# Will this change to a Trainium2 kernel pass its check?

The kernel runs 3 model parts in a row (beit, qwen317, starcoder3) on the 8 cores of one Trainium2 chip. It is written with Tile and Bass and kept as a source tree under src/, which a build step joins into one file. The check builds it, runs it in the instruction-level simulator with the race detector on, and compares the outputs with a reference. The source before the change passes.

## The change

~~~diff
--- a/src/qwen317/attention.py
+++ b/src/qwen317/attention.py
@@ -4,6 +4,7 @@
 from src.common.matmul import accumulate, flip
 from src.common.softmax import peak, weigh
 from src.common.stream import landed
+from src.common.warm import warm
 from src.qwen317.plan import part
 def score(k, at, m, turned):
     nc, s, t = k.nc, k.s, k.t
@@ -31,7 +32,7 @@
             last = nc.tensor.transpose(bank[:, i:i + 128], t.qp[:, 2 * m + e, r * 128:r * 128 + 128], t.ident[:])
     last.then_inc(s.pn, 1)
     by_act(k, t.qpts[:, m, :256 * b], bank[:, :256 * b], (s.pn, n + 1), s.fn[n % 4])
-    nc.tensor.wait_ge(s.fn[(n + 1) % 4], (n + 1) // 4)
+    warm(k, n + 1, 3)
     nc.tensor.wait_ge(s.fn[n % 4], n // 4 + 1)
     for e in range(2):
         for r in range(b):
--- a/src/qwen317/plan.py
+++ b/src/qwen317/plan.py
@@ -15,7 +15,7 @@
            ("qp", [128, 4, 256], BF), ("qpts", [128, 2, 512], BF), ("qmix", [128, 2, 256], BF)),
     *stack(A + 62_720, 0, 3, ("qcg", [128, 2, 3, 128], F32), ("qsg", [128, 2, 3, 128], F32), ("qcs", [128, 2, 2, 64], BF), ("qg", [128, 2, 128], BF)),
     *stack(A + 62_720, 5, 9, ("qrows", [33, 3072], BF)),
-    *stack(A + 42_752, 2, 3, ("qz", [128, 256, 8], BF)),
+    *stack(6_400, 2, 3, ("qz", [128, 256, 8], BF)),
     *stack(A + 42_752, 4, 5, ("qhall", [128, 256, 16], BF)),
     *stack(A + 50_944, 2, 5, ("qhs", [128, 32, 16], BF), ("qzs", [128, 32, 8], BF)),
     *stack(A + 52_480, 2, 6, ("qx", [128, 32, 16], F32)),
--- a/src/schedule.py
+++ b/src/schedule.py
@@ -132,22 +132,25 @@
     at = q_qkv.product(k, at, 0, 8)
     at = q_qkv.rotate(k, at, 0)
     at = b_mlp.down(k, at, 1, 3, turned, 2)
-    n = at.n
-    at = q_qkv.turn(k, at, 0)
-    at = q_attn.score(k, at, 0, n)
-    at = q_qkv.product(k, at, 1, 8)
-    at = q_qkv.rotate(k, at, 1)
-    at = q_attn.mix(k, at, 0, u)
-    for eng in (nc.scalar, nc.vector):
-        for x in (5, 6):
-            eng.wait_ge(s.sent[x], 16)
-    at = q_attn.project(k, at, 0, at.n - 1, 10)
-    n = at.n
-    at = q_qkv.turn(k, at, 1)
-    at = q_attn.score(k, at, 1, n)
-    warm(k, at.n, 3)
-    at = q_attn.mix(k, at, 1, u + 2)
-    at = q_attn.project(k, at, 1, at.n - 1, 11)
+    warm(k, at.n, 4)
+    for m in range(2):
+        n = at.n
+        if m == 1:
+            at = q_qkv.product(k, at, 1, 8)
+            at = q_qkv.rotate(k, at, 1)
+            warm(k, at.n, 8)
+            n = at.n
+        at = q_qkv.turn(k, at, m)
+        warm(k, at.n, 3)
+        at = q_attn.score(k, at, m, n)
+        warm(k, at.n, 6)
+        at = q_attn.mix(k, at, m, u + 2 * m)
+        warm(k, at.n, 2)
+        if m == 0:
+            for eng in (nc.scalar, nc.vector):
+                for x in (5, 6):
+                    eng.wait_ge(s.sent[x], 16)
+        at = q_attn.project(k, at, m, at.n - 1, 10 + m)
     done, n = (s.pw, 2 * at.w), at.n
     at = b_mlp.up(k, at, 2, 4)
     at = q_tok.enter_sum(k, at, 0, 10)
~~~

## Review

The change moves tile qz from A + 42_752 to 6_400 and rewrites the schedule with warm calls. How do score, mix and project in attention.py use semaphores and banks?

~~~text
$ cat -n src/qwen317/attention.py | sed -n '1,80p'
1	from src.common import exchange
2	from src.common.arena import narrow, narrow16, wide
3	from src.common.evac import by_act, by_dve
4	from src.common.matmul import accumulate, flip
5	from src.common.softmax import peak, weigh
6	from src.common.stream import landed
7	from src.qwen317.plan import part
8	def score(k, at, m, turned):
9	    nc, s, t = k.nc, k.s, k.t
10	    wd = (m + 1) * 128
11	    nc.tensor.wait_ge(s.fn[turned % 4], turned // 4 + 1)
12	    nc.tensor.wait_ge(s.cp, 6)
13	    for e in range(2):
14	        w = at.w + e
15	        nc.tensor.wait_ge(s.fw[w % 2], 2 * (w // 2))
16	        nc.tensor.matmul(wide(k, w)[:, :wd], t.qkt[:, e, m * 128:wd], t.qkt[:, 2, :wd], start=True, stop=False)
17	        nc.tensor.matmul(wide(k, w)[:, m * 128:wd], t.ident[:], t.mask[:], start=False, stop=True).then_inc(s.pw, 2)
18	    for e in range(2):
19	        peak(k, at.soft + e, at.w + e, wd, t.qp[:, 2 * m + e, :wd])
20	    for e in range(2):
21	        weigh(k, at.soft + e, at.w + e, t.qp[:, 2 * m + e, :wd])
22	    return at._replace(w=at.w + 2, soft=at.soft + 2)
23	def mix(k, at, m, u):
24	    nc, s, t, n, b = k.nc, k.s, k.t, at.n, m + 1
25	    bank = narrow16(k, n)
26	    nc.tensor.wait_ge(s.fn[n % 4], n // 4)
27	    nc.tensor.wait_ge(s.sp, u + 2)
28	    for e in range(2):
29	        for r in range(b):
30	            i = (e * b + r) * 128
31	            last = nc.tensor.transpose(bank[:, i:i + 128], t.qp[:, 2 * m + e, r * 128:r * 128 + 128], t.ident[:])
32	    last.then_inc(s.pn, 1)
33	    by_act(k, t.qpts[:, m, :256 * b], bank[:, :256 * b], (s.pn, n + 1), s.fn[n % 4])
34	    nc.tensor.wait_ge(s.fn[(n + 1) % 4], (n + 1) // 4)
35	    nc.tensor.wait_ge(s.fn[n % 4], n // 4 + 1)
36	    for e in range(2):
37	        for r in range(b):
38	            i = (e * b + r) * 128
39	            last = nc.tensor.matmul(narrow(k, n + 1)[:, e * 128:e * 128 + 128], t.qval[:, r, :], t.qpts[:, m, i:i + 128], start=r == 0, stop=r == m)
40	    last.then_inc(s.pn, 1)
41	    by_act(k, t.qmix[:, m, :], narrow(k, n + 1)[:, :256], (s.pn, n + 2), s.fn[(n + 1) % 4])
42	    return at._replace(n=n + 2)
43	def project(k, at, m, mixed, x):
44	    nc, s, t = k.nc, k.s, k.t
45	    landed(k, nc.tensor, "qo_w")
46	    nc.tensor.wait_ge(s.fn[mixed % 4], mixed // 4 + 1)
47	    for i in range(2):
48	        w = at.w + i
49	        nc.tensor.wait_ge(s.fw[w % 2], 2 * (w // 2))
50	        for h in range(2):
51	            cols, half = slice(1024 * i + 512 * h, 1024 * i + 512 * h + 512), slice(512 * h, 512 * h + 512)
52	            accumulate(k, wide(k, w)[:, half], lambda e: t.qmix[:, m, e * 128:e * 128 + 128], lambda e: t.qo_w[:, e, cols], 2).then_inc(s.pw, 1)
53	            (by_act if h else by_dve)(k, part(k, m)[:, cols], wide(k, w)[:, half], (s.pw, 2 * w + 1 + h), s.fw[w % 2])
54	    send(k, x, m, (at.w, at.w + 1))
55	    return at._replace(w=at.w + 2)
56	def send(k, x, m, ends):
57	    for w in ends:
58	        k.nc.gpsimd.wait_ge(k.s.fw[w % 2], 2 * (w // 2) + 2)
59	    exchange.scatter(k, x, k.t.qgot[:, m:m + 1, :], part(k, m)[:].unsqueeze(1))
~~~

What order of steps does schedule.py set around the changed lines?

~~~text
$ cat -n src/schedule.py | sed -n '60,139p'
60	    qwen.small(k, nc.gpsimd)
61	    nc.gpsimd.dma_start(t.srow[:], k.ins["starcoder3_b_up"][:].unsqueeze(0)).then_inc(s.vec2, 16)
62	    k.pid = nc.sync.partition_id()
63	    stream.issue(k, beit.loads(k, 1))
64	    stream.issue(k, qwen.loads(k, 0))
65	    stream.issue(k, beit.mlp_loads(k))
66	    for part in (1, 2, 3):
67	        stream.issue(k, qwen.loads(k, part), 2)
68	def beit_front(k):
69	    nc, s, t = k.nc, k.s, k.t
70	    at, turned = b_qkv.run(k, At())
71	    b_qkv.vectors(k)
72	    tables.vectors(k)
73	    at = b_res.start(k, at)
74	    nc.gpsimd.wait_ge(s.pn, at.n)
75	    exchange.grant(k, 0)
76	    nc.gpsimd.wait_ge(s.credit[0], 16)
77	    b_attn.ready(k, turned)
78	    return b_attn.run(k, at, (3, 4, 0, 1, 2), {3: (0, (3,)), 4: (1, (4,)), 2: (2, (0, 1, 2))}, {})
79	def beit_handover(k, at):
80	    nc, s, t = k.nc, k.s, k.t
81	    last, rest, made, w, g = (3, 4), (0, 1, 2), [], t.qqkv_w, qwen.vec(k, "qwen317_g_a")
82	    for eng in (nc.scalar, nc.vector):
83	        eng.wait_ge(s.cd, 13)
84	        landed(k, eng, "qwq", "qwk", "qwv")
85	    scale(k, w, g, 8)
86	    at = b_mlp.enter_sum(k, at, (0, 1), last)
87	    warm(k, at.n, 2)
88	    at = b_mlp.enter_center(k, at, last)
89	    warm(k, at.n, 2)
90	    at = b_mlp.enter_finish(k, at, 3, last)
91	    merge(k, w, 8, range(3))
92	    warm(k, at.n, 3)
93	    at = b_mlp.enter_sum(k, at, (2,), rest)
94	    warm(k, at.n, 3)
95	    nc.tensor.wait_ge(s.vec2, b_qkv.VEC2)
96	    at = b_mlp.enter_center(k, at, rest)
97	    warm(k, at.n, 2)
98	    made.append(at.n)
99	    at = b_mlp.up(k, at, 3, 3)
100	    at = b_mlp.enter_finish(k, at, 4, rest)
101	    b_mlp.activate(k, 0, made[0])
102	    made.append(at.n)
103	    at = b_mlp.up(k, at, 4, 3)
104	    b_mlp.activate(k, 1, made[1])
105	    for i, m in enumerate(last):
106	        at = mlp_down(k, at, m, i, made[i], i)
107	        b_mlp.send(k, 5 + i, (m,), (at.w - 1,))
108	    merge(k, w, 8, range(3, 8))
109	    tables.build(k)
110	    y = t.by[:, 48:, :]
111	    norm.table(k)
112	    warm(k, at.n, 4)
113	    at = b_mlp.leave(k, at, (5, 6), last)
114	    at = norm.rms_sum(k, at, y)
115	    warm(k, at.n, 4)
116	    at = q_tok.arrive(k, at, 8, y)
117	    for m in (0, 1):
118	        made.append(at.n)
119	        at = b_mlp.up(k, at, m, 4)
120	        b_mlp.activate(k, 2 + m, made[2 + m])
121	    at = mlp_down(k, at, 0, 2, made[2], 2)
122	    norm.table(k)
123	    n = at.n
124	    return b_mlp.turn(k, at, 3, made[3]), n
125	def mlp_down(k, at, m, i, made, sent):
126	    n = at.n
127	    at = b_mlp.turn(k, at, i, made)
128	    return b_mlp.down(k, at, m, i, n, sent)
129	def qwen_attention(k, at, turned):
130	    nc, s, t = k.nc, k.s, k.t
131	    u, before = at.soft, at.n - 1
132	    at = q_qkv.product(k, at, 0, 8)
133	    at = q_qkv.rotate(k, at, 0)
134	    at = b_mlp.down(k, at, 1, 3, turned, 2)
135	    n = at.n
136	    at = q_qkv.turn(k, at, 0)
137	    at = q_attn.score(k, at, 0, n)
138	    at = q_qkv.product(k, at, 1, 8)
139	    at = q_qkv.rotate(k, at, 1)
~~~

Which lines in src define or call warm, and which name qz?

~~~text
$ grep -rnE '\bwarm\b|\bqz\b' src
src/qwen317/tokens.py:9:    exchange.gather(k, x, spread(t.qz[:]), t.qzs[:].rearrange("p (m t) c -> p m (t c)", t=16))
src/qwen317/plan.py:18:    *stack(A + 42_752, 2, 3, ("qz", [128, 256, 8], BF)),
src/qwen317/qkv.py:10:    accumulate(k, wide(k, w)[:, :512], lambda j: t.qz[:, m * 128:m * 128 + 128, j], lambda j: t.qqkv_w[:, j, :], 8).then_inc(s.pw, 2)
src/schedule.py:9:from src.common.warm import warm
src/schedule.py:56:    warm(k, 0, 20)
src/schedule.py:87:    warm(k, at.n, 2)
src/schedule.py:89:    warm(k, at.n, 2)
src/schedule.py:92:    warm(k, at.n, 3)
src/schedule.py:94:    warm(k, at.n, 3)
src/schedule.py:97:    warm(k, at.n, 2)
src/schedule.py:112:    warm(k, at.n, 4)
src/schedule.py:115:    warm(k, at.n, 4)
src/schedule.py:148:    warm(k, at.n, 3)
src/schedule.py:154:    warm(k, at.n, 2)
src/schedule.py:161:    warm(k, at.n, 2)
src/schedule.py:192:        warm(k, at.n, 5)
src/schedule.py:195:        warm(k, at.n, 3)
src/schedule.py:197:        warm(k, at.n, 3)
src/common/warm.py:2:def warm(k, n, count):
src/beit/attention.py:8:from src.common.warm import warm
src/beit/attention.py:54:    warm(k, at.n, 9)
src/beit/attention.py:71:            warm(k, last, 2 - 3 * i)
src/beit/qkv.py:8:from src.common.warm import warm
src/beit/qkv.py:25:            warm(k, at.n + done, 2)
~~~

qz is written by the gather at line 9 of src/qwen317/tokens.py and read by the product at line 10 of src/qwen317/qkv.py. What does warm wait on, which bank does it write, and does it increment anything?

~~~text
$ cat -n src/common/warm.py | sed -n '1,40p'
1	from src.common.arena import narrow
2	def warm(k, n, count):
3	    nc, s = k.nc, k.s
4	    nc.tensor.wait_ge(s.fn[n % 4], n // 4)
5	    for _ in range(count):
6	        nc.tensor.matmul(narrow(k, n), k.t.ident[:], k.t.zeros[:], start=True, stop=True)
~~~

warm waits for fn of its bank at n // 4 and increments nothing, so the new calls add that wait and matmuls whose moving operand is the tile zeros. Which counts do product, rotate and turn wait on and raise?

~~~text
$ cat -n src/qwen317/qkv.py | sed -n '1,80p'
1	from src.common.arena import narrow16, wide
2	from src.common.evac import by_act
3	from src.common.matmul import accumulate, flip
4	from src.common.types import AF, OP
5	def product(k, at, m, x):
6	    nc, s, t, w = k.nc, k.s, k.t, at.w
7	    nc.tensor.wait_ge(s.got[x], 16)
8	    nc.tensor.wait_ge(s.gd, 8)
9	    nc.tensor.wait_ge(s.fw[w % 2], 2 * (w // 2))
10	    accumulate(k, wide(k, w)[:, :512], lambda j: t.qz[:, m * 128:m * 128 + 128, j], lambda j: t.qqkv_w[:, j, :], 8).then_inc(s.pw, 2)
11	    nc.scalar.wait_ge(s.pw, 2 * w + 2)
12	    nc.scalar.copy(t.qn[:, m].rearrange("t h d -> t (h d)"), wide(k, w)[:, :384]).then_inc(s.ra, 1)
13	    nc.scalar.copy(t.qval[:, m, :], wide(k, w)[:, 384:512]).then_inc(s.fw[w % 2], 2)
14	    return at._replace(w=w + 1)
15	def rotate(k, at, m):
16	    nc, s, t = k.nc, k.s, k.t
17	    qk, v, sw, ms, rd, ra = t.qn[:, m], t.qv[:, m], t.qsw[:, m], t.qms[:, m], 3 * m, 4 * m + 1
18	    nc.scalar.wait_ge(s.ra, ra)
19	    for h in range(3):
20	        last = nc.scalar.activation(t.qjunk[:, m, h], qk[:, h], AF.Square, accum_out=ms[:, h:h + 1])
21	    last.then_inc(s.ra, 1)
22	    nc.scalar.wait_ge(s.ra, ra + 1)
23	    nc.scalar.activation(ms, ms, AF.Ln, bias=t.eps[:, 0:1], scale=1.0 / 128).then_inc(s.ra, 1)
24	    nc.scalar.wait_ge(s.ra, ra + 2)
25	    nc.scalar.activation(ms, ms, AF.Exp, scale=-0.5).then_inc(s.ra, 1)
26	    nc.vector.wait_ge(s.ra, ra)
27	    nc.vector.wait_ge(s.cd, 14)
28	    nc.vector.tensor_tensor(sw[:, :, :64], qk[:, :, 64:], t.qsg[:, m, :, :64], op=OP.mult)
29	    nc.vector.tensor_tensor(sw[:, :, 64:], qk[:, :, :64], t.qsg[:, m, :, 64:], op=OP.mult)
30	    nc.vector.tensor_tensor(v, qk, t.qcg[:, m], op=OP.mult).then_inc(s.rd, 1)
31	    nc.vector.wait_ge(s.rd, rd + 1)
32	    nc.vector.tensor_tensor(v, v, sw, op=OP.add).then_inc(s.rd, 1)
33	    nc.vector.wait_ge(s.rd, rd + 2)
34	    nc.vector.wait_ge(s.ra, ra + 3)
35	    nc.vector.tensor_tensor(t.qrot[:, m, :].rearrange("t (h d) -> t h d", h=3), v, ms.unsqueeze(2).to_broadcast([128, 3, 128]), op=OP.mult).then_inc(s.rd, 1)
36	    return at
37	def turn(k, at, m):
38	    n = at.n
39	    k.nc.tensor.wait_ge(k.s.rd, 3 * m + 3)
40	    flip(k, n, k.t.qrot[:, m, :], 3)
41	    by_act(k, k.t.qkt[:, :, m * 128:m * 128 + 128], narrow16(k, n)[:, :384].rearrange("p (h q) -> p h q", h=3), (k.s.pn, n + 1), k.s.fn[n % 4])
42	    return at._replace(n=n + 1)
~~~

When is the gather into qz issued, and what does its issuing queue wait for?

~~~text
$ cat -n src/qwen317/tokens.py | sed -n '1,60p'
1	from src.common import exchange, norm
2	from src.common.matmul import fold
3	from src.common.types import OP
4	from src.qwen317.plan import vec
5	def arrive(k, at, x, y):
6	    nc, s, t = k.nc, k.s, k.t
7	    at = norm.rms_finish(k, at, y, None, 1024, 0, t.qzs[:])
8	    nc.gpsimd.wait_ge(s.nd, at.dve)
9	    exchange.gather(k, x, spread(t.qz[:]), t.qzs[:].rearrange("p (m t) c -> p m (t c)", t=16))
10	    nc.vector.tensor_copy(t.qx[:].rearrange("p t (h j) -> p t h j", h=2), y.unsqueeze(2).to_broadcast([128, 32, 2, 8])).then_inc(s.nd, 1)
11	    return at._replace(dve=at.dve + 1)
12	def enter_sum(k, at, m, x):
13	    nc, s, t, n = k.nc, k.s, k.t, at.n
14	    own = slice(16 * m, 16 * m + 16)
15	    nc.tensor.wait_ge(s.got[x], 16)
16	    sums = fold(k, n, [t.qgot[:, m, :]], 16)
17	    nc.vector.wait_ge(s.nd, at.dve)
18	    nc.vector.wait_ge(s.pn, n + 1)
19	    nc.vector.tensor_tensor(t.qx[:, own, :], t.qx[:, own, :], sums, op=OP.add).then_inc(s.fn[n % 4], 1)
20	    nc.vector.wait_ge(s.fn[n % 4], n // 4 + 1)
21	    return norm.rms_sum(k, at._replace(n=n + 1), t.qx[:, own, :])
22	def enter_finish(k, at, m, x):
23	    nc, s, t = k.nc, k.s, k.t
24	    own = slice(16 * m, 16 * m + 16)
25	    at = norm.rms_finish(k, at, t.qx[:, own, :], vec(k, "qwen317_g_m"), 2048, 0, t.qhs[:, own, :])
26	    nc.gpsimd.wait_ge(s.nd, at.dve)
27	    exchange.gather(k, x, spread(t.qhall[:])[:, m:m + 1], t.qhs[:, own, :].rearrange("p (m t) c -> p m (t c)", t=16))
28	    return at
29	def leave(k, at, m, x_in):
30	    nc, s, t, n = k.nc, k.s, k.t, at.n
31	    own = slice(16 * m, 16 * m + 16)
32	    nc.tensor.wait_ge(s.got[x_in], 16)
33	    sums = fold(k, n, [t.qgot[:, m, :]], 16)
34	    nc.vector.wait_ge(s.pn, n + 1)
35	    nc.vector.tensor_tensor(t.qy[:, own, :], t.qx[:, own, :], sums, op=OP.add).then_inc(s.fn[n % 4], 1)
36	    nc.vector.wait_ge(s.fn[n % 4], n // 4 + 1)
37	    return at._replace(n=n + 1)
38	def spread(hall):
39	    return hall.rearrange("p (m r t) c -> p m r (t c)", r=8, t=16)
~~~

Which arena bases and phase rules govern the offset 6_400 and the phases 2 to 3?

~~~text
$ cat -n src/common/arena.py | sed -n '1,80p'
1	from types import SimpleNamespace
2	from src.common.types import BF, F32
3	SBUF = 212_640
4	FIXED, BEIT_W, ACTS, QWEN_W = 0, 18_432, 43_008, 113_664
5	def stack(offset, born, dies, *items):
6	    rows = []
7	    for name, shape, dtype in items:
8	        size = 4 if dtype is F32 else 2
9	        for d in shape[1:]:
10	            size *= d
11	        rows.append((name, shape, dtype, offset, -(-size // 32) * 32, born, dies))
12	        offset += -(-size // 32) * 32
13	    return rows
14	def check(rows):
15	    for i, (name, _, _, at, size, born, dies) in enumerate(rows):
16	        assert at + size <= SBUF, (name, at + size)
17	        for other, _, _, at2, size2, born2, dies2 in rows[:i]:
18	            assert name != other and (at + size <= at2 or at2 + size2 <= at or dies < born2 or dies2 < born), (name, other)
19	def place(nc, base, rows):
20	    check(rows)
21	    return SimpleNamespace(**{name: nc.alloc_sbuf_tensor_at(name, shape, dtype, offset=base + at) for name, shape, dtype, at, *_ in rows})
22	def wide(k, w):
23	    return k.psum[:, w % 2 * 1024:w % 2 * 1024 + 1024]
24	def narrow(k, n):
25	    b = 4 + n % 4
26	    return k.psum[:, b * 512:b * 512 + 512]
27	def narrow16(k, n):
28	    return narrow(k, n).bitcast(BF)
~~~

Which tiles are placed by stack in all of src, and at which offsets and phases?

~~~text
$ grep -rnE 'stack\(|^ +\("[a-z0-9_]+", \[' src
src/starcoder3/plan.py:7:    *stack(14_848, 0, 9, ("srow", [1, 768], BF)),
src/starcoder3/plan.py:8:    *stack(6_144, 0, 9, ("pick", [33, 32], BF)),
src/starcoder3/plan.py:9:    *stack(Q, 4, 7, ("sup0_w", [128, 16, 768], BF)),
src/starcoder3/plan.py:10:    *stack(arena.BEIT_W + 12_288, 5, 7, ("sup1_w", [128, 8, 768], BF)),
src/starcoder3/plan.py:11:    *stack(Q + 36_864, 6, 7, ("sdown_w", [128, 6, 3072], BF)),
src/starcoder3/plan.py:12:    *stack(A + 10_240, 5, 6, ("shall0", [128, 128, 24], BF)),
src/starcoder3/plan.py:13:    *stack(A + 24_576, 5, 7, ("shall1", [128, 128, 24], BF)),
src/starcoder3/plan.py:14:    *stack(A + 37_376, 5, 7, ("sx", [128, 32, 24], F32), ("shs", [128, 32, 24], BF)),
src/starcoder3/plan.py:15:    *stack(Q + 86_016, 6, 7, ("shr", [128, 2, 768], BF)),
src/starcoder3/plan.py:16:    *stack(A, 7, 7, ("spart", [128, 2, 3072], BF), ("shidt", [128, 2, 768], BF)),
src/starcoder3/plan.py:17:    *stack(A + 42_752, 7, 7, ("srows", [16, 6, 1024], BF)),
src/starcoder3/plan.py:18:    *stack(Q + 73_728, 7, 7, ("sgot", [128, 2, 3072], BF)),
src/starcoder3/plan.py:19:    *stack(arena.BEIT_W, 7, 7, *((f"sout{i}", [128, 1024], BF) for i in range(6))),
src/qwen317/plan.py:9:    *stack(4_096, 0, 9, ("qvec", [128, 80], BF), ("qvecf", [128, 80], F32), ("qms", [128, 2, 3], F32), ("qy", [128, 32, 16], BF)),
src/qwen317/plan.py:10:    *stack(arena.QWEN_W, 0, 3, ("qqkv_w", [128, 16, 512], BF), ("qo_w", [128, 2, 2048], BF)),
src/qwen317/plan.py:11:    *stack(arena.QWEN_W + 24_576, 0, 5, ("qgu_w", [128, 2, 16, 768], BF)),
src/qwen317/plan.py:12:    *stack(arena.QWEN_W + 73_728, 4, 5, ("qdown_w", [128, 6, 2048], BF)),
src/qwen317/plan.py:13:    *stack(arena.QWEN_W + 73_728, 2, 3, ("qn", [128, 2, 3, 128], F32), ("qsw", [128, 2, 3, 128], F32), ("qrot", [128, 2, 384], BF),
src/qwen317/plan.py:14:           ("qjunk", [128, 2, 3, 128], BF), ("qv", [128, 2, 3, 128], F32), ("qkt", [128, 3, 256], BF), ("qval", [128, 2, 128], BF),
src/qwen317/plan.py:15:           ("qp", [128, 4, 256], BF), ("qpts", [128, 2, 512], BF), ("qmix", [128, 2, 256], BF)),
src/qwen317/plan.py:16:    *stack(A + 62_720, 0, 3, ("qcg", [128, 2, 3, 128], F32), ("qsg", [128, 2, 3, 128], F32), ("qcs", [128, 2, 2, 64], BF), ("qg", [128, 2, 128], BF)),
src/qwen317/plan.py:17:    *stack(A + 62_720, 5, 9, ("qrows", [33, 3072], BF)),
src/qwen317/plan.py:18:    *stack(A + 42_752, 2, 3, ("qz", [128, 256, 8], BF)),
src/qwen317/plan.py:19:    *stack(A + 42_752, 4, 5, ("qhall", [128, 256, 16], BF)),
src/qwen317/plan.py:20:    *stack(A + 50_944, 2, 5, ("qhs", [128, 32, 16], BF), ("qzs", [128, 32, 8], BF)),
src/qwen317/plan.py:21:    *stack(A + 52_480, 2, 6, ("qx", [128, 32, 16], F32)),
src/qwen317/plan.py:22:    *stack(A + 16_384, 3, 6, ("qgot", [128, 2, 2048], BF)),
src/qwen317/plan.py:23:    *stack(A + 30_720, 3, 6, ("qpart0", [128, 2048], BF)),
src/qwen317/plan.py:24:    *stack(A + 6_144, 3, 6, ("qpart1", [128, 2048], BF)),
src/qwen317/plan.py:25:    *stack(arena.BEIT_W, 5, 5, ("qact", [128, 2, 768], F32), ("qhr", [128, 2, 768], BF), ("qhidt", [128, 2, 768], BF)),
src/common/arena.py:5:def stack(offset, born, dies, *items):
src/common/consts.py:3:ROWS = stack(
src/common/consts.py:5:    ("ones", [128, 128], F32), ("one", [1, 128], BF), ("eps", [128, 2], F32),
src/common/consts.py:6:) + stack(13_824, 0, 9, ("zeros", [128, 512], BF))
src/beit/plan.py:8:    *stack(1_920, 0, 9, ("bvec", [128, 64], BF), ("bvecf", [128, 64], F32), ("lsbo", [128, 8], F32), ("lsbd", [128, 8], F32),
src/beit/plan.py:9:           ("mx", [128, 4], F32), ("rs", [128, 4], F32), ("nsum", [128, 48], F32), ("nrstd", [128, 48], F32),
src/beit/plan.py:10:           ("bst", [128, 2, 2, 6], F32), ("bmv", [128, 5, 2], F32), ("brs", [128, 5], F32), ("brow", [1, 512], BF)),
src/beit/plan.py:11:    *stack(arena.BEIT_W, 0, 1, ("bqkv_w", [128, 3, 8, 128], BF), ("bo_w", [128, 1024], BF)),
src/beit/plan.py:12:    *stack(arena.BEIT_W + 8_192, 0, 4, ("bup_w", [128, 8, 512], BF), ("bdown_w", [128, 4, 1024], BF)),
src/beit/plan.py:13:    *stack(arena.ACTS, 0, 0, ("bx", [128, 5, 1024], BF), ("bh0", [128, 8, 640], BF), ("bxn", [128, 2, 1024], BF)),
(56 lines in all)
~~~

What do the rest of qwen_attention and the functions after it hold, lines 140 to 215 of schedule.py?

~~~text
$ cat -n src/schedule.py | sed -n '140,215p'
140	    at = q_attn.mix(k, at, 0, u)
141	    for eng in (nc.scalar, nc.vector):
142	        for x in (5, 6):
143	            eng.wait_ge(s.sent[x], 16)
144	    at = q_attn.project(k, at, 0, at.n - 1, 10)
145	    n = at.n
146	    at = q_qkv.turn(k, at, 1)
147	    at = q_attn.score(k, at, 1, n)
148	    warm(k, at.n, 3)
149	    at = q_attn.mix(k, at, 1, u + 2)
150	    at = q_attn.project(k, at, 1, at.n - 1, 11)
151	    done, n = (s.pw, 2 * at.w), at.n
152	    at = b_mlp.up(k, at, 2, 4)
153	    at = q_tok.enter_sum(k, at, 0, 10)
154	    warm(k, at.n, 2)
155	    at = q_tok.enter_finish(k, at, 0, 13)
156	    b_mlp.activate(k, 4, n, before)
157	    at = mlp_down(k, at, 2, 4, n, 2)
158	    b_mlp.send(k, 12, (0, 1, 2), [at.w - 1])
159	    norm.table(k)
160	    at = q_tok.enter_sum(k, at, 1, 11)
161	    warm(k, at.n, 2)
162	    at = q_tok.enter_finish(k, at, 1, 14)
163	    at = b_mlp.leave(k, at, (12,), (0, 1, 2))
164	    at = rows(k, at, t.by[:], t.brows[:], (s.nd, at.dve), (by_act, by_act))
165	    return at, done, (at.n - 2, at.n - 1)
166	def qwen_mlp(k, at, attention_done, y0):
167	    nc, s, t = k.nc, k.s, k.t
168	    nc.sync.wait_ge(*attention_done)
169	    stream.issue(k, qwen.loads(k, 4, (s.got[14], 16)))
170	    stream.issue(k, star.loads(k, 0, ()))
171	    stream.issue(k, star.loads(k, 1, ()))
172	    nc.gpsimd.wait_ge(s.got[14], 16)
173	    publish(k, 19, k.y[0], t.brows[:], y0)
174	    ups = []
175	    for m in range(2):
176	        w = at.w
177	        for i in range(2):
178	            for h in range(2):
179	                q_mlp.block(k, w + i, w, m, i, h, 13 + m)
180	        at = at._replace(w=w + 2)
181	        ups.append(w + 1)
182	    for part in (2, 3):
183	        stream.issue(k, star.loads(k, part, ((s.pw, 2 * at.w), (s.got[18], 16))))
184	    nc.gpsimd.wait_ge(s.sent[12], 16)
185	    for m in range(2):
186	        at = q_mlp.down(k, at, m, ups[m], 10 + m)
187	        q_attn.send(k, 15 + m, m, (at.w - 2, at.w - 1))
188	    nc.gpsimd.wait_ge(s.pw, 2 * at.w)
189	    exchange.grant(k, 1)
190	    norm.table(k)
191	    for m in range(2):
192	        warm(k, at.n, 5)
193	        n = at.n
194	        at = s_tok.arrive_sum(k, q_tok.leave(k, at, m, 15 + m), m, n)
195	        warm(k, at.n, 3)
196	        at = s_tok.arrive_center(k, at, m)
197	        warm(k, at.n, 3)
198	        at = s_tok.arrive_finish(k, at, m, 17 + m)
199	    at = rows(k, at, t.qy[:], t.qrows[:32, :2048], (s.fn[n % 4], n // 4 + 1), (by_act, by_act))
200	    for n in (at.n - 4, at.n - 3):
201	        nc.scalar.wait_ge(s.fn[n % 4], n // 4 + 1)
202	    nc.scalar.copy(t.qrows[:32, 2048:], t.qrows[:32, :1024]).then_inc(s.res2, 1)
203	    return at, range(at.n - 4, at.n)
204	def publish(k, x, y, out, ends):
205	    for n in ends:
206	        k.nc.gpsimd.wait_ge(k.s.fn[n % 4], n // 4 + 1)
207	    exchange.gather_rows(k, x, y[:, :].rearrange("(m r p) f -> m r p f", p=16, r=8), out)
208	def star_mlp(k, at, y1):
209	    nc, s, t = k.nc, k.s, k.t
210	    w = at.w
211	    for m in range(2):
212	        for h in range(2):
213	            s_mlp.block(k, w + m, m, h, 17 + m)
214	    at = at._replace(w=w + 2)
215	    for eng in (nc.scalar, nc.vector):
~~~

The list is cut at 40 of 56 lines, so it may not show every tile near 6_400. Which constants lie at what offsets?

~~~text
$ cat -n src/common/consts.py | sed -n '1,40p'
1	from src.common.arena import stack
2	from src.common.types import AX, BF, F32, OP
3	ROWS = stack(
4	    0, 0, 9, ("ident", [128, 128], BF), ("flip", [128, 128], BF), ("mask", [128, 128], BF), ("sel", [128, 16], BF),
5	    ("ones", [128, 128], F32), ("one", [1, 128], BF), ("eps", [128, 2], F32),
6	) + stack(13_824, 0, 9, ("zeros", [128, 512], BF))
7	def build(k):
8	    nc, s, t = k.nc, k.s, k.t
9	    for i, (m, value, pattern, base, op, fill) in enumerate((
10	        (t.ident, 1.0, [[-1, 128]], 0, OP.is_equal, 0.0),
11	        (t.flip, 1.0, [[1, 128]], -127, OP.is_equal, 0.0),
12	        (t.mask, 0.0, [[-1, 128]], 0, OP.is_ge, -1e30),
13	    )):
14	        nc.gpsimd.memset(m[:], value).then_inc(s.cp, 1)
15	        nc.gpsimd.wait_ge(s.cp, 2 * i + 1)
16	        nc.gpsimd.affine_select(
17	            out=m[:], in_=m[:], pattern=pattern, base=base, channel_multiplier=1, compare_op=op, fill=fill,
18	        ).then_inc(s.cp, 1)
19	    for e in range(2):
20	        nc.vector.memset(t.bqkt[64 - 64 * e:128 - 64 * e, e, :], 0.0)
21	    nc.vector.memset(t.pick[32:33, :], 1.0)
22	    nc.vector.memset(t.zeros[:], 0.0).then_inc(s.cd, 1)
23	    nc.vector.memset(t.ones[:], 1.0).then_inc(s.cd, 1)
24	    nc.vector.memset(t.one[:], 1.0).then_inc(s.cd, 1)
25	    nc.vector.memset(t.eps[:, 0:1], 1e-6).then_inc(s.cd, 1)
26	    nc.vector.memset(t.eps[:, 1:2], 1e-5).then_inc(s.cd, 1)
27	    nc.vector.wait_ge(s.cp, 2)
28	    with nc.allow_low_precision("each sum is of one 1 and seven 0"):
29	        nc.vector.tensor_copy(t.pick[:32, :], t.ident[:32, :32])
30	        nc.vector.tensor_reduce(t.sel[:], t.ident[:].rearrange("k (r p) -> k p r", p=16), axis=AX.X, op=OP.add).then_inc(s.cd, 1)
~~~

Which tiles of the beit plan lie between 6_208 and 13_824, or at A + 42_752, and in which phases?

~~~text
$ cat -n src/beit/plan.py | sed -n '1,50p'
1	from concourse import bass
2	from src.common import arena
3	from src.common.arena import stack
4	from src.common.stream import by_features, by_rows
5	from src.common.types import BF, F32
6	VECTORS = ("g_a", "b_a", "b_o", "ls_a", "g_m", "b_m", "b_down", "ls_m")
7	ROWS = [
8	    *stack(1_920, 0, 9, ("bvec", [128, 64], BF), ("bvecf", [128, 64], F32), ("lsbo", [128, 8], F32), ("lsbd", [128, 8], F32),
9	           ("mx", [128, 4], F32), ("rs", [128, 4], F32), ("nsum", [128, 48], F32), ("nrstd", [128, 48], F32),
10	           ("bst", [128, 2, 2, 6], F32), ("bmv", [128, 5, 2], F32), ("brs", [128, 5], F32), ("brow", [1, 512], BF)),
11	    *stack(arena.BEIT_W, 0, 1, ("bqkv_w", [128, 3, 8, 128], BF), ("bo_w", [128, 1024], BF)),
12	    *stack(arena.BEIT_W + 8_192, 0, 4, ("bup_w", [128, 8, 512], BF), ("bdown_w", [128, 4, 1024], BF)),
13	    *stack(arena.ACTS, 0, 0, ("bx", [128, 5, 1024], BF), ("bh0", [128, 8, 640], BF), ("bxn", [128, 2, 1024], BF)),
14	    *stack(arena.ACTS, 1, 5, ("bgot_r", [128, 3, 1024], BF)),
15	    *stack(arena.ACTS + 6_144, 1, 2, ("bgot_l", [128, 2, 1024], BF)),
16	    *stack(arena.ACTS + 10_240, 1, 4, ("bhall_r", [128, 384, 8], BF)),
17	    *stack(arena.ACTS + 16_384, 1, 2, ("bhall_l", [128, 256, 8], BF)),
18	    *stack(arena.ACTS + 20_480, 1, 1, ("bpts", [128, 2, 640], BF), ("bmix", [128, 128], BF)),
19	    *stack(arena.ACTS + 24_576, 0, 4, ("bpart_r", [128, 3, 1024], BF)),
20	    *stack(arena.ACTS + 30_720, 0, 2, ("bpart_l", [128, 2, 1024], BF)),
21	    *stack(arena.ACTS + 34_816, 0, 5, ("bxt", [128, 80, 8], F32)),
22	    *stack(arena.ACTS + 37_376, 0, 4, ("bhs", [128, 80, 8], BF)),
23	    *stack(arena.ACTS + 38_656, 0, 1, ("bqkv", [128, 5, 384], BF), ("bqkt", [128, 3, 640], BF), ("bpos", [128, 2, 1152], BF), ("bp", [128, 2, 2, 640], BF)),
24	    *stack(arena.ACTS + 38_656, 2, 4, ("bhr", [128, 2, 512], BF), ("bhidt", [128, 2, 512], BF)),
25	    *stack(arena.ACTS + 56_064, 0, 0, ("bxr", [80, 1024], BF), ("bbias", [1, 384], BF)),
26	    *stack(12_288, 0, 0, ("bbiasf", [128, 384], F32)),
27	    *stack(arena.ACTS + 56_064, 1, 7, ("nx", [128, 512], F32), ("nsq", [128, 512], F32)),
28	    *stack(16_384, 2, 9, ("by", [128, 80, 8], BF)),
29	    *stack(arena.ACTS + 60_160, 5, 9, ("brows", [80, 1024], BF)),
30	]
31	def loads(k, part):
32	    ins, t = k.ins, k.t
33	    x = lambda m: (f"bx{m}", [(t.bx[:, m, :], ins["beit_x"][m * 128:m * 128 + 128, :])], None)
34	    if part == 0:
35	        yield x(0)
36	        yield x(1)
37	        for i, n in enumerate("qkv"):
38	            yield f"bw{n}", [(t.bqkv_w[:, i], ins[f"beit_w_{n}"].rearrange("(p j) n -> p j n", j=8))], None
39	        for m in range(2, 5):
40	            yield x(m)
41	        return
42	    yield "bxr", [(t.bxr[16 * m:16 * m + 16, :], ins["beit_x"][bass.ds(k.pid * 16 + m * 128, 16), :]) for m in range(5)], None
43	    rows = [ins["beit_pos_bias"][e:e + 1, 0:1152] for e in range(2)]
44	    yield "bpos", [(t.bpos[:, e, :], bass.AP(row.tensor, row.offset, [[1, 128], [1, 1152]])) for e, row in enumerate(rows)], None
45	    yield "bo_w", [(t.bo_w[:], ins["beit_w_o"][:, :])], None
46	def mlp_loads(k):
47	    ins, t = k.ins, k.t
48	    yield "bup_w", by_features(t.bup_w, ins["beit_w_up"], 0), None
49	    yield "bdown_w", by_rows(t.bdown_w, ins["beit_w_down"], 1024), None
50	def vec(k, name, f32=True):
~~~

None of the rows read lies in 6_400 to 10_496 (6_400 + 256 * 8 * 2). Do flip and accumulate in matmul.py wait for the bank before they write?

~~~text
$ cat -n src/common/matmul.py | sed -n '1,50p'
1	from src.common.arena import narrow, narrow16
2	def accumulate(k, out, left, right, n, row=None, first=0):
3	    nc = k.nc
4	    for j in range(first, n):
5	        last = nc.tensor.matmul(out, left(j), right(j), start=j == 0, stop=j == n - 1 and row is None)
6	    if row is not None:
7	        last = nc.tensor.matmul(out, k.t.one[:], row, start=False, stop=True)
8	    return last
9	def accumulate_begin(k, out, left, right, n):
10	    for j in range(n):
11	        k.nc.tensor.matmul(out, left(j), right(j), start=j == 0, stop=False)
12	def flip(k, n, rows, count):
13	    nc, s = k.nc, k.s
14	    bank = narrow16(k, n)
15	    nc.tensor.wait_ge(s.fn[n % 4], n // 4)
16	    for i in range(count):
17	        last = nc.tensor.transpose(bank[:, i * 128:i * 128 + 128], rows[:, i * 128:i * 128 + 128], k.t.ident[:])
18	    last.then_inc(s.pn, 1)
19	def fold(k, n, parts, chunks):
20	    nc, s = k.nc, k.s
21	    sums = narrow(k, n)[:, :16 * len(parts) * chunks].rearrange("p (t c) -> p t c", c=chunks)
22	    nc.tensor.wait_ge(s.fn[n % 4], n // 4)
23	    for i, part in enumerate(parts):
24	        for c in range(chunks):
25	            h, j = divmod(c, 8)
26	            last = nc.tensor.matmul(sums[:, 16 * i:16 * i + 16, c], part[:, h * 1024 + j:h * 1024 + 1024:8], k.t.sel[:], start=True, stop=True)
27	    last.then_inc(s.pn, 1)
28	    return sums
~~~

flip and fold in matmul.py wait fn for n // 4, as warm does. The lines read leave no hazard that fires.

## Verdict

1. The change moves qz to 6_400, replaces one wait in mix by warm, runs project 0 before product 1 and adds warm calls.
2. Memory: qz ends at 6_400 + 4_096 = 10_496. Below it pick ends at 6_208; above it bbiasf starts at 12_288 and zeros at 13_824. The plans and consts.py place no other tile there.
3. Early qhall: got[10] now proves less, since project 0 precedes product 1, so gather 13 of another core may land at A + 42_752 before product 1 reads qz. The old address would risk a data race; the new one removes it. This risk weighs most.
4. qgot and qpart: scatter 10 still follows got[8], hence the receivers' reads of bhall_l; both engines still wait for sent[5] and sent[6] before project 0 writes qpart0.
5. Banks: warm waits fn[n % 4] >= n // 4, as flip and fold do, raises nothing, and writes before the bank's next transpose or matmul on the same engine. In mix it keeps the removed wait.
6. Counts: n, w, soft totals stay; product 1 takes w + 4, score 1 w + 5 and w + 6, whose fw wait covers qval. ra and rd keep their m order; turned is reset before turn 1.
7. Queues: sent[5] and sent[6] follow earlier sends. No cycle appears. The kernel likely passes.

Forecast: passes.

## The check

~~~text
tile_stack_beit_qwen317_starcoder3.py: 33 modules, 1300 lines
Relative error of output 0 in the simulator: 3.371e-03
Relative error of output 1 in the simulator: 4.970e-03
Relative error of output 2 in the simulator: 5.536e-03
1 passed
~~~

## What the pass rests on

The check passed with relative errors of 3.371e-03, 4.970e-03 and 5.536e-03. The move of qz is the choice to test. Which lines in lib/concourse name RaceCondition, a vector clock or happens-before?

~~~text
$ grep -rnE 'RaceCondition|vector.?clock|happens.before|potentially conflicting' lib/concourse
(library or docs, not printed)
~~~

The grep pointed to lib/concourse/race_detector.pyi, lines 41 to 54 and 141, and showed no method. Does race_detector.pyi say how the detector orders a remote write against a read on the receiving core?

~~~text
$ cat -n lib/concourse/race_detector.pyi | sed -n '55,134p'
(library or docs, not printed)
~~~

Lines 73 to 75 of race_detector.pyi say that a remote transfer carries its sender's clock to the receiving core, so order, not only time, is likely judged. Does qz at its old address fail under the new order?

Placing qz at 6_400 keeps it clear of qhall at A + 42_752. In the new order scatter 10 follows project 0 and precedes product 1, so got[10] on another core proves nothing about product 1 here. That core's gather 13, which needs got[10] but not got[11], may write qhall m = 0 (42_752 to 46_848 above A) over qz m = 1 (44_800 to 46_848 above A), which the tensor engine reads in product 1. With the old address the unordered remote write and read should give a RaceCondition.

~~~diff
--- a/src/qwen317/plan.py
+++ b/src/qwen317/plan.py
@@ -15,7 +15,7 @@
            ("qp", [128, 4, 256], BF), ("qpts", [128, 2, 512], BF), ("qmix", [128, 2, 256], BF)),
     *stack(A + 62_720, 0, 3, ("qcg", [128, 2, 3, 128], F32), ("qsg", [128, 2, 3, 128], F32), ("qcs", [128, 2, 2, 64], BF), ("qg", [128, 2, 128], BF)),
     *stack(A + 62_720, 5, 9, ("qrows", [33, 3072], BF)),
-    *stack(6_400, 2, 3, ("qz", [128, 256, 8], BF)),
+    *stack(A + 42_752, 2, 3, ("qz", [128, 256, 8], BF)),
     *stack(A + 42_752, 4, 5, ("qhall", [128, 256, 16], BF)),
     *stack(A + 50_944, 2, 5, ("qhs", [128, 32, 16], BF), ("qzs", [128, 32, 8], BF)),
     *stack(A + 52_480, 2, 6, ("qx", [128, 32, 16], F32)),
~~~

Data race: the build should accept the placement, and the race detector should raise RaceCondition between the remote write of gather 13 into qhall and the tensor engine's read of qz in product 1.

~~~text
tile_stack_beit_qwen317_starcoder3.py: 33 modules, 1300 lines
E   concourse.bass_interp.WorkerRaceCondition: Worker process crashed during simulation: 1 (exit code 1), 2 (exit code 1), 4 (exit code 1), 5 (exit code 1), 7 (exit code 1)
E   Worker 1 raised bass_rust.RaceCondition: Multi-core race on timed_kernel/qhall_168: prior op issued by core 0, current op issued by core 7 (detected on core 0)
E   WRITE(timed_kernel/qhall_168) without proper synchronization with prior op READ(timed_kernel/qz_167) which is core 0 PE instruction #522, but this WRITE is only synchronized with core 0 PE instructions through #521.
E   Prior Instruction I-1695 :  PE Matmult wait:S[fw1]>=18 out=[dt.float32@psum_set+1024:[[4096, 128], [1, 512]]] in=[dt.bfloat16@timed_kernel/qqkv_w_148_set:[[8192, 128], [1, 512]], dt.bfloat16@timed_kernel/qz_167_set+1024:[[2048, 128], [8, 128]]] start_tensor_calc=True stop_tensor_calc=False tile_size=(128, 128) tile_position=(0, 0)  layer=timed_kernel
E   Current Instruction I-1883 :  PL RemoteDMABroadcastHostgenTriggerAnt wait:S[nd]>=25 out=[dt.bfloat16@timed_kernel/qhall_168_set:[[4096, 128], [1, 2048]]] in=[dt.bfloat16@timed_kernel/qhs_169_set:[[512, 128], [1, 256]]] contiguous_bytes=512 remote_sem=153 remote_sem_name=got13 local_sem_update=SyncUpdate(sync_type='semaphore', id=197, ant_name='sent13', update_mode='sem-add-imm', update_value=16, update_reg=None) src_stride_d=0 src_stride_i=262144 src_stride_j=0 dst_stride_s=512 dst_stride_i=262144 dst_stride_j=0 dim_i=128 dim_j=1 dst_shared=False cce=0 cce_dtype=0 replica_group_size=8 port_peer_only=False  layer=timed_kernel
E   Prior READ AP: PhysicalAccessPattern(ap=[[2048, 128], [8, 128]], offset=1024, dtype=dt.bfloat16, dynamic_ap_info=None, memref='timed_kernel/qz_167', memsetref='timed_kernel/qz_167_set', shape_register=None, bass_ap=None)
E   Current WRITE AP: PhysicalAccessPattern(ap=[[4096, 128], [1, 256]], offset=1792, dtype=dt.bfloat16, dynamic_ap_info=None, memref='timed_kernel/qhall_168', memsetref='timed_kernel/qhall_168_set', shape_register=None, bass_ap=None)
E   Shadow view of prior READ:871
E   Shadow view of current WRITE:993
E   Prior Instruction Traceback:
E     File "test_sim_stack_beit_qwen317_starcoder3.py", line 1161, in test_tile_stack_beit_qwen317_starcoder3
E       _rtest()
E     File "test_sim_stack_beit_qwen317_starcoder3.py", line 867, in test_tile_stack_beit_qwen317_starcoder3
E       _ret = tile_stack_beit_qwen317_starcoder3_kernel(tc, ins, outs)
E     File "src/main.py:14, in tile_stack_beit_qwen317_starcoder3_kernel
E       schedule__run(tc, ins, outs)
E     File "src/schedule.py:27, in schedule__run
E       at, attention_done, y0 = schedule__qwen_attention(k, at, turned)
E     File "src/schedule.py:139, in schedule__qwen_attention
E       at = qwen317_qkv__product(k, at, 1, 8)
E     File "src/qwen317/qkv.py:10, in qwen317_qkv__product
E       common_matmul__accumulate(k, common_arena__wide(k, w)[:, :512], lambda j: t.qz[:, m * 128:m * 128 + 128, j], lambda j: t.qqkv_w[:, j, :], 8).then_inc(s.pw, 2)
E     File "src/common/matmul.py:5, in common_matmul__accumulate
E       last = nc.tensor.matmul(out, left(j), right(j), start=j == 0, stop=j == n - 1 and row is None)
E   Current Instruction Traceback:
E     File "test_sim_stack_beit_qwen317_starcoder3.py", line 1161, in test_tile_stack_beit_qwen317_starcoder3
E       _rtest()
E     File "test_sim_stack_beit_qwen317_starcoder3.py", line 867, in test_tile_stack_beit_qwen317_starcoder3
E       _ret = tile_stack_beit_qwen317_starcoder3_kernel(tc, ins, outs)
E     File "src/main.py:14, in tile_stack_beit_qwen317_starcoder3_kernel
E       schedule__run(tc, ins, outs)
E     File "src/schedule.py:27, in schedule__run
E       at, attention_done, y0 = schedule__qwen_attention(k, at, turned)
E     File "src/schedule.py:158, in schedule__qwen_attention
E       at = qwen317_tokens__enter_finish(k, at, 0, 13)
E     File "src/qwen317/tokens.py:27, in qwen317_tokens__enter_finish
E       common_exchange__gather(k, x, qwen317_tokens__spread(t.qhall[:])[:, m:m + 1], t.qhs[:, own, :].rearrange("p (m t) c -> p m (t c)", t=16))
E     File "src/common/exchange.py:5, in common_exchange__gather
E       return k.nc.gpsimd.remote_dma_broadcast_einops(
E     File "concourse/bass.py", line 830, in remote_dma_broadcast_einops
E   (The other workers' errors are in this exception's `raised`, and on stderr.)
1 failed
~~~

## Why

In src/schedule.py the change puts project 0, which sends scatter 10, ahead of product 1, so got[10] on another core no longer shows that product 1 has read qz. That core's gather 13 writes qhall, which src/qwen317/plan.py places at A + 42_752, where qz used to start. Moving qz to 6_400 separates the two tiles, and the changed kernel passed. With only qz moved back, the run ended in a RaceCondition: core 7's write of qhall was not ordered after core 0's tensor-engine read of qz in product 1. The runs do not isolate the added warm calls. In these runs, with qz and qhall sharing bytes, the kernel passed with product 1 ahead of project 0 and failed with it behind, while with separate bytes the latter order passed.

Read before the verdict: src/qwen317/attention.py:1-80, src/schedule.py:60-139, src/common/warm.py:1-40, src/qwen317/qkv.py:1-80, src/qwen317/tokens.py:1-60, src/common/arena.py:1-80, src/schedule.py:140-215, src/common/consts.py:1-40, src/beit/plan.py:1-50, src/common/matmul.py:1-50.
